# Will this change to a Trainium2 kernel pass its check?

The kernel runs 3 model parts in a row (ast, sdxl, stablelm) on the 8 cores of one Trainium2 chip. It is written with Tile and Bass and kept as a source tree under src/, which a build step joins into one file. The check builds it, runs it in the instruction-level simulator with the race detector on, and compares the outputs with a reference. The source before the change passes.

## The change

~~~diff
--- a/src/sdxl/cross_attention.py
+++ b/src/sdxl/cross_attention.py
@@ -123,7 +123,7 @@
     queries(k, p, lambda: marks.extend([scores(k, p, 0), scores(k, p, 1)]))
     k.stream.window(52)
     k.pe.wait(nc.scalar, k.pe.at)
-    warm = lambda n: k.warm(n, k.arena.banks[1])
+    warm = lambda n, bank=1: k.warm(n, k.arena.banks[bank])
     rows.append(maxima(k, p, 0, marks[1]))
     marks += [scores(k, p, 2), scores(k, p, 3)]
     done.append(probs(k, p, 0, rows[0]))
@@ -135,22 +135,21 @@
     divided = [values(k, p, 0, done[0])]
     rows.append(maxima(k, p, 2, marks[4]))
     warm(1)
-    done.append(probs(k, p, 2, rows[2]))
-    warm(2)
-    divided.append(values(k, p, 1, done[1]))
-    turn(k, p, 0, divided[0])
-    divided.append(values(k, p, 2, done[2]))
     k.loaded("sdxl_b_co", nc.tensor)
     bias, banks = p.wide_of("b_co"), k.arena.banks[0:4]
     cols = [slice(at, at + n) for _, _, at, n in PIECES]
     start = lambda n: seed(k, banks[n], bias[:, cols[n]], (0, p.x[:, cols[n]]))
-    seeds = [start(0)]
-    warm(1)
+    seeds = [start(0), start(1)]
+    done.append(probs(k, p, 2, rows[2]))
+    warm(1, 7)
+    divided.append(values(k, p, 1, done[1]))
+    turn(k, p, 0, divided[0])
+    seeds.append(start(2))
+    divided.append(values(k, p, 2, done[2]))
+    seeds.append(start(3))
+    warm(1, 7)
     turn(k, p, 1, divided[1])
-    seeds += [start(1), start(2)]
-    k.warm(1, k.arena.banks[5])
-    turn(k, p, 2, divided[2])
-    seeds.append(start(3))
     nc.scalar.preload_act_table(ACTF.Gelu_apprx_tanh)
-    project(k, p, "sdxl_co", p.mix_in, PIECES, banks, seeds, [(range(CHUNKS), None)], ready=p.turned)
+    phases, last = [(range(4), None), (range(4, CHUNKS), None)], lambda: turn(k, p, 2, divided[2])
+    project(k, p, "sdxl_co", p.mix_in, PIECES, banks, seeds, phases, meanwhile=last, ready=p.turned)
 
--- a/src/stablelm/heads.py
+++ b/src/stablelm/heads.py
@@ -1,63 +1,71 @@
 from src.common.chip import ARMS, rank_of
 from src.common.dims import ALU, BF16, DIE, HEAD, P
 from src.common.exchange import ENGINES
-from src.stablelm.config import LOCAL, PAIRS, PART, XN_CHUNKS
+from src.stablelm.config import LOCAL, OWN, PAIRS, PART, XN_CHUNKS
 from src.stablelm.weights import NAMES, scaled
 def bias_of(p, name, b):
     n = PAIRS * NAMES.index(name) + b
     return p.bias[:, n : n + 1]
-def project(k, p, name, bank, b):
+def project(k, p, name, bank, b, slots=slice(0, DIE), at=0):
     nc = k.nc
-    bank.claim(nc.tensor)
+    if slots.start == 0 and at == 0:
+        bank.claim(nc.tensor)
     for tally, mark in p.scaled[name]:
         tally.wait(nc.tensor, mark)
-    out = bank.ap[:, :LOCAL].rearrange("p (r n) -> p r n", r=DIE)
+    a, z = (at + OWN * s for s in (slots.start, slots.stop))
+    out = bank.ap[:, a:z].rearrange("p (r n) -> p r n", n=OWN)
     for c in range(XN_CHUNKS):
         w = scaled(k, p, name, c)
-        ins = nc.tensor.matmul(out, lhsT=w[:, b * P : (b + 1) * P], rhs=p.hT_all[:, :, c, :], start=c == 0, stop=c == XN_CHUNKS - 1)
+        ins = nc.tensor.matmul(out, lhsT=w[:, b * P : (b + 1) * P], rhs=p.hT_all[:, slots, c, :], start=c == 0, stop=c == XN_CHUNKS - 1)
     m = k.pe.tick(ins)
-    if b == PAIRS - 1:
+    if b == PAIRS - 1 and slots.stop == DIE:
         for i in range(2):
             k.stream.release(f"lm_{name}{i}", m)
     return m
 def qkv(k, p):
     nc, banks = k.nc, k.arena.banks
     k.dve.wait(nc.vector, p.bias_mark)
-    for tally, mark in (p.h_own, p.got["lm_h"]):
+    for tally, mark in (p.h_own, p.got["lm_pair"]):
         tally.wait(nc.tensor, mark)
-    lag = None
+    places = {"k": banks[3:5], "v": banks[6:8]}
+    own, others = slice(0, DIE // 2), slice(DIE // 2, DIE)
+    def blocks(name, n, slots):
+        for b in range(2 * n, 2 * n + 2):
+            m = project(k, p, name, places[name][n], b, slots, b % 2 * LOCAL)
+        return m
+    for name in "kv":
+        for n in range(2):
+            blocks(name, n, own)
+    tally, mark = p.got["lm_h"]
+    tally.wait(nc.tensor, mark)
+    lags = []
+    for n in range(2):
+        m = blocks("k", n, others)
+        if lags:
+            unite(k, p, *lags.pop(0))
+        lags += [spin(k, p, "k", b, places["k"][n], m, b % 2 * LOCAL) for b in range(2 * n, 2 * n + 2)]
+        bank = places["v"][n]
+        k.pe.wait(nc.scalar, blocks("v", n, others))
+        k.act.tick(nc.scalar.copy(p.vT[:, 2 * n : 2 * n + 2, :].rearrange("p b n -> p (b n)"), bank.ap[:, : 2 * LOCAL]))
+        bank.give(k.act)
+        unite(k, p, *lags.pop(0))
+    v_mark, (lag,) = k.act.at, lags
     for b in range(PAIRS):
-        turned = spin(k, p, "k", b, banks[b % 2])
-        if lag:
-            unite(k, p, *lag)
+        turned = spin(k, p, "q", b, banks[b % 2], project(k, p, "q", banks[b % 2], b))
+        unite(k, p, *lag)
         lag = turned
-    for b in range(PAIRS):
-        bank = banks[4 + b % 2]
-        k.pe.wait(nc.scalar, project(k, p, "v", bank, b))
-        k.act.tick(nc.scalar.copy(p.vT[:, b, :], bank.ap[:, :LOCAL]))
-        bank.give(k.act)
-        if lag:
-            unite(k, p, *lag)
-            lag = None
+        if b == 0:
             far(k, p, "lm_K", p.K[0:HEAD], p.K_far[0:HEAD])
-    v_mark = k.act.at
-    for b in range(PAIRS):
-        turned = spin(k, p, "q", b, banks[b % 2])
-        if b == 0:
             turn_values(k, p, v_mark)
             far(k, p, "lm_V", p.V[:PART], p.V_far[:PART])
-        if lag:
-            unite(k, p, *lag)
-        lag = turned
     p.lag = lag
-def spin(k, p, name, b, bank):
+def spin(k, p, name, b, bank, mark, at=0):
     V, n = k.nc.vector, len(p.united)
-    m = project(k, p, name, bank, b)
-    k.pe.wait(V, m)
+    k.pe.wait(V, mark)
     if n > 1:
         k.pe.wait(V, p.united[n - 2])
     for out, factor in zip(p.turns[n % 2], (p.cos, p.sin)):
-        k.dve.tick(V.scalar_tensor_tensor(out[:], bank.ap[:, :LOCAL], bias_of(p, name, b), factor[:], ALU.add, ALU.mult))
+        k.dve.tick(V.scalar_tensor_tensor(out[:], bank.ap[:, at : at + LOCAL], bias_of(p, name, b), factor[:], ALU.add, ALU.mult))
     bank.give(k.dve)
     p.united.append(0)
     return name, b, n, k.dve.at
@@ -69,10 +77,16 @@
     p.united[n] = k.pe.tick(nc.tensor.matmul(bank.ap[:, :LOCAL], lhsT=p.tables[:, :P], rhs=with_sin[:], start=False, stop=True))
     k.pe.wait(nc.scalar, k.pe.at)
     out = p.K if name == "k" else p.Q
+    for arm in nc.scalar.switch_core_id(n=ARMS):
+        for side in range(2):
+            rows = slice(side * HEAD, (side + 1) * HEAD)
+            dst, src = (t.rearrange("p (a n) -> p a n", a=2) for t in (out[:HEAD, 2 * b + side, :], bank.ap[rows, :LOCAL]))
+            nc.scalar.copy(dst[:, ::-1] if second_pair(arm) else dst, src).then_inc(k.act.sem, 1)
     for side in range(2):
-        rows = slice(side * HEAD, (side + 1) * HEAD)
-        p.turned[name, 2 * b + side] = k.act.tick(nc.scalar.copy(out[:HEAD, 2 * b + side, :], bank.ap[rows, :LOCAL]))
+        p.turned[name, 2 * b + side] = k.act.expect(1)
     bank.give(k.act)
+def second_pair(arm):
+    return rank_of(arm) % DIE >= DIE // 2
 def turn_values(k, p, mark):
     nc, banks = k.nc, k.arena.banks
     k.act.wait(nc.tensor, mark)
@@ -83,8 +97,11 @@
         for b in range(PAIRS):
             ins = nc.tensor.transpose(out[:, b * P : (b + 1) * P], p.vT[:, b, c * PART : (c + 1) * PART], k.ident[:])
         k.pe.wait(eng, k.pe.tick(ins))
-        dst, src = p.V[:PART, c, :, :HEAD], out[:, : PAIRS * P].rearrange("r (h e) -> r h e", e=HEAD)
-        tally.tick(nc.vector.tensor_copy(dst, src) if eng is nc.vector else nc.scalar.copy(dst, src))
+        src = out[:, : PAIRS * P].rearrange("r (h e) -> r h e", e=HEAD)
+        for arm in eng.switch_core_id(n=ARMS):
+            dst = p.V[:PART, 1 - c if second_pair(arm) else c, :, :HEAD]
+            (nc.vector.tensor_copy(dst, src) if eng is nc.vector else nc.scalar.copy(dst, src)).then_inc(tally.sem, 1)
+        tally.expect(1)
         bank.give(tally)
 def far(k, p, name, src, dst):
     pool, ex = k.nc.gpsimd, k.exchange
--- a/src/stablelm/inputs.py
+++ b/src/stablelm/inputs.py
@@ -4,6 +4,8 @@
 from src.common.norm import layer_norm
 from src.stablelm.config import EPS, OWN, OWN_COLS, Y_WIDTH
 BANKS = ((0, 5, False), (5, 10, True))
+def slot(me, rank):
+    return (rank % DIE) ^ (me % DIE & 2)
 def share(k, p, filler):
     nc, ex = k.nc, k.exchange
     odd = slice(1, 96, 2)
@@ -12,13 +14,14 @@
         tally.wait(nc.gpsimd, tally.at)
     flat = lambda t: t.rearrange("p c n -> p (c n)")
     for d in range(1, DIE):
-        ex.send("lm_h", lambda me, to: [(flat(p.hT[:]), flat(p.hT_all[:, me % DIE]))], distances=(d,))
+        ex.send("lm_h" if d > 1 else "lm_pair", lambda me, to: [(flat(p.hT[:]), flat(p.hT_all[:, slot(to, me)]))], distances=(d,))
     k.dve.wait(nc.scalar, k.dve.at)
     k.act.wait(nc.scalar, k.act.at)
     for arm in nc.scalar.switch_core_id(n=ARMS):
-        nc.scalar.copy(flat(p.hT_all[:, rank_of(arm) % DIE]), flat(p.hT[:])).then_inc(k.act.sem, 1)
+        nc.scalar.copy(flat(p.hT_all[:, slot(rank_of(arm), rank_of(arm))]), flat(p.hT[:])).then_inc(k.act.sem, 1)
     p.h_own = k.act, k.act.expect(1)
-    p.got["lm_h"] = ex.got("lm_h")
+    for name in ("lm_pair", "lm_h"):
+        p.got[name] = ex.got(name)
 def residual(k, p):
     nc, ex = k.nc, k.exchange
     pick = k.ident[: 2 * OWN, 1 : 2 * OWN : 2]
--- a/src/stablelm/layer.py
+++ b/src/stablelm/layer.py
@@ -51,7 +51,7 @@
         fold(k, p, "q", c)
     p.scaled["q"] = [(k.dve, k.dve.at), (k.act, k.act.at)]
     add_biases(k, p, bank)
-    k.warm(7, k.arena.banks[3])
+    k.warm(3, k.arena.banks[4])
 def project(k, p):
     k.stream.window(17, k.exchange.left("lm_h"))
     for pt in p.PT:
~~~

## Review

The change reorders bank seeds in cross attention and splits the stablelm K and V projections by rank pairs. What do the lines of src/stablelm/heads.py before the change show about claims, gives and marks of the banks?

~~~text
$ cat -n src/stablelm/heads.py | sed -n '1,80p'
1	from src.common.chip import ARMS, rank_of
2	from src.common.dims import ALU, BF16, DIE, HEAD, P
3	from src.common.exchange import ENGINES
4	from src.stablelm.config import LOCAL, PAIRS, PART, XN_CHUNKS
5	from src.stablelm.weights import NAMES, scaled
6	def bias_of(p, name, b):
7	    n = PAIRS * NAMES.index(name) + b
8	    return p.bias[:, n : n + 1]
9	def project(k, p, name, bank, b):
10	    nc = k.nc
11	    bank.claim(nc.tensor)
12	    for tally, mark in p.scaled[name]:
13	        tally.wait(nc.tensor, mark)
14	    out = bank.ap[:, :LOCAL].rearrange("p (r n) -> p r n", r=DIE)
15	    for c in range(XN_CHUNKS):
16	        w = scaled(k, p, name, c)
17	        ins = nc.tensor.matmul(out, lhsT=w[:, b * P : (b + 1) * P], rhs=p.hT_all[:, :, c, :], start=c == 0, stop=c == XN_CHUNKS - 1)
18	    m = k.pe.tick(ins)
19	    if b == PAIRS - 1:
20	        for i in range(2):
21	            k.stream.release(f"lm_{name}{i}", m)
22	    return m
23	def qkv(k, p):
24	    nc, banks = k.nc, k.arena.banks
25	    k.dve.wait(nc.vector, p.bias_mark)
26	    for tally, mark in (p.h_own, p.got["lm_h"]):
27	        tally.wait(nc.tensor, mark)
28	    lag = None
29	    for b in range(PAIRS):
30	        turned = spin(k, p, "k", b, banks[b % 2])
31	        if lag:
32	            unite(k, p, *lag)
33	        lag = turned
34	    for b in range(PAIRS):
35	        bank = banks[4 + b % 2]
36	        k.pe.wait(nc.scalar, project(k, p, "v", bank, b))
37	        k.act.tick(nc.scalar.copy(p.vT[:, b, :], bank.ap[:, :LOCAL]))
38	        bank.give(k.act)
39	        if lag:
40	            unite(k, p, *lag)
41	            lag = None
42	            far(k, p, "lm_K", p.K[0:HEAD], p.K_far[0:HEAD])
43	    v_mark = k.act.at
44	    for b in range(PAIRS):
45	        turned = spin(k, p, "q", b, banks[b % 2])
46	        if b == 0:
47	            turn_values(k, p, v_mark)
48	            far(k, p, "lm_V", p.V[:PART], p.V_far[:PART])
49	        if lag:
50	            unite(k, p, *lag)
51	        lag = turned
52	    p.lag = lag
53	def spin(k, p, name, b, bank):
54	    V, n = k.nc.vector, len(p.united)
55	    m = project(k, p, name, bank, b)
56	    k.pe.wait(V, m)
57	    if n > 1:
58	        k.pe.wait(V, p.united[n - 2])
59	    for out, factor in zip(p.turns[n % 2], (p.cos, p.sin)):
60	        k.dve.tick(V.scalar_tensor_tensor(out[:], bank.ap[:, :LOCAL], bias_of(p, name, b), factor[:], ALU.add, ALU.mult))
61	    bank.give(k.dve)
62	    p.united.append(0)
63	    return name, b, n, k.dve.at
64	def unite(k, p, name, b, n, ready):
65	    nc, bank, (with_cos, with_sin) = k.nc, k.arena.banks[2 + n % 2], p.turns[n % 2]
66	    k.dve.wait(nc.tensor, ready)
67	    bank.claim(nc.tensor)
68	    nc.tensor.matmul(bank.ap[:, :LOCAL], lhsT=k.ident[:], rhs=with_cos[:], start=True, stop=False)
69	    p.united[n] = k.pe.tick(nc.tensor.matmul(bank.ap[:, :LOCAL], lhsT=p.tables[:, :P], rhs=with_sin[:], start=False, stop=True))
70	    k.pe.wait(nc.scalar, k.pe.at)
71	    out = p.K if name == "k" else p.Q
72	    for side in range(2):
73	        rows = slice(side * HEAD, (side + 1) * HEAD)
74	        p.turned[name, 2 * b + side] = k.act.tick(nc.scalar.copy(out[:HEAD, 2 * b + side, :], bank.ap[rows, :LOCAL]))
75	    bank.give(k.act)
76	def turn_values(k, p, mark):
77	    nc, banks = k.nc, k.arena.banks
78	    k.act.wait(nc.tensor, mark)
79	    for c, (eng, tally) in enumerate(((nc.vector, k.dve), (nc.scalar, k.act))):
80	        bank = banks[6 + c]
~~~

The change also alters the receive slots of hT_all and adds the exchange name lm_pair. What do the lines of src/stablelm/inputs.py show about the send and the own copy?

~~~text
$ cat -n src/stablelm/inputs.py | sed -n '1,80p'
1	from src.common.chip import ARMS, rank_of
2	from src.common.dims import DIE
3	from src.common.heads import token_runs
4	from src.common.norm import layer_norm
5	from src.stablelm.config import EPS, OWN, OWN_COLS, Y_WIDTH
6	BANKS = ((0, 5, False), (5, 10, True))
7	def share(k, p, filler):
8	    nc, ex = k.nc, k.exchange
9	    odd = slice(1, 96, 2)
10	    layer_norm(k, p.y1, EPS, BANKS, None, None, out=p.hT, cols=odd, again=3, filler=filler)
11	    for tally in (k.dve, k.act):
12	        tally.wait(nc.gpsimd, tally.at)
13	    flat = lambda t: t.rearrange("p c n -> p (c n)")
14	    for d in range(1, DIE):
15	        ex.send("lm_h", lambda me, to: [(flat(p.hT[:]), flat(p.hT_all[:, me % DIE]))], distances=(d,))
16	    k.dve.wait(nc.scalar, k.dve.at)
17	    k.act.wait(nc.scalar, k.act.at)
18	    for arm in nc.scalar.switch_core_id(n=ARMS):
19	        nc.scalar.copy(flat(p.hT_all[:, rank_of(arm) % DIE]), flat(p.hT[:])).then_inc(k.act.sem, 1)
20	    p.h_own = k.act, k.act.expect(1)
21	    p.got["lm_h"] = ex.got("lm_h")
22	def residual(k, p):
23	    nc, ex = k.nc, k.exchange
24	    pick = k.ident[: 2 * OWN, 1 : 2 * OWN : 2]
25	    for bank, at, n in zip(k.arena.banks[0:3], (0, 512, 1024), (512, 512, 256)):
26	        bank.claim(nc.tensor)
27	        ins = nc.tensor.matmul(bank.ap[:OWN, :n], lhsT=pick, rhs=p.y1[:, at : at + n], start=True, stop=True)
28	        k.pe.wait(nc.scalar, k.pe.tick(ins))
29	        k.act.tick(nc.scalar.copy(p.x_odd[:, at : at + n], bank.ap[:OWN, :n]))
30	        bank.give(k.act)
31	    k.act.wait(nc.gpsimd, k.act.at)
32	    def plan(me, to):
33	        out, done = [], 0
34	        while done < OWN_COLS:
35	            col = (OWN_COLS * (to % DIE) + done) % Y_WIDTH
36	            n = min(OWN_COLS - done, Y_WIDTH - col)
37	            for row, c, chunk, q in token_runs(0, count=OWN, at=OWN * (me % DIE)):
38	                out.append((p.x_odd[row : row + c, col : col + n], p.xres[q : q + c, chunk, done : done + n]))
39	            done += n
40	        return out
41	    ex.send("lm_x", plan, distances=range(DIE))
42	    p.got["lm_x"] = ex.got("lm_x")
~~~

The heads.py lines showed unite claiming bank 2 + n % 2, and V.scalar_tensor_tensor applying p.cos and p.sin per column before the new swap; inputs.py showed the rank slots. Hazards: rotary columns, shared banks, exchange counts. The rotary table order is open, since slot(to, me) permutes columns and the diff leaves the tables untouched. Which lines of src create p.cos and p.sin, and which use hT_all or lm_h?

~~~text
$ grep -rnE '\bcos\b|\bsin\b|rot_|hT_all|"lm_h"|rank_of\(|\bPART\b|\bLOCAL\b' src
src/sdxl/plan.py:54:        self.hT_all = a.shared("hT_all", [P, 4, CHUNKS, OWN], BF16)
src/schedule.py:71:        if rank_of(arm) == 0:
src/common/section.py:23:        if rank_of(arm) in ranks:
src/common/arena.py:56:    hT_all=(49920, 7680),
src/common/chip.py:10:def rank_of(arm):
src/common/mlp.py:15:    buffer = p.hT_all if buffer is None else buffer
src/common/mlp.py:56:                bank.ap[:, :OWN], lhsT=weights(k, c, names[i], m, j), rhs=p.hT_all[:, 0, j, :], start=n == 0, stop=n == len(p.h_ready) - 1
src/common/mlp.py:84:                            rhs=p.hT_all[:, slots[0] : slots[-1] + 1, j, :],
src/common/exchange.py:35:            me = rank_of(arm)
src/common/exchange.py:54:                idle.append(rank_of(arm))
src/common/exchange.py:58:                if rank_of(arm) in idle:
src/ast/plan.py:64:        self.hTq = self.hT_all = a.shared("ast_hT", [P, DIE, CHUNKS, OWN], BF16)
src/stablelm/config.py:6:LOCAL = 192
src/stablelm/config.py:7:PART = 96
src/stablelm/layer.py:5:from src.stablelm.config import CHUNKS, NEVER, PART, XN_CHUNKS
src/stablelm/layer.py:17:    pool(lambda: nc.gpsimd.memset(p.Q[PART : PART + 1], 1.0))
src/stablelm/layer.py:19:    pool(lambda: nc.gpsimd.memset(p.V_far[PART:P], 0.0))
src/stablelm/layer.py:22:        if rank_of(arm) < DIE:
src/stablelm/layer.py:23:            for n, (t, value) in enumerate(((p.K_far[PART : PART + 1], NEVER), (p.K_far[0:HEAD], 0.0), (p.V_far[:PART], 0.0))):
src/stablelm/layer.py:56:    k.stream.window(17, k.exchange.left("lm_h"))
src/stablelm/layer.py:58:        k.pool.tick(k.nc.gpsimd.memset(pt.ap[PART:P], 0.0))
src/stablelm/inputs.py:15:        ex.send("lm_h", lambda me, to: [(flat(p.hT[:]), flat(p.hT_all[:, me % DIE]))], distances=(d,))
src/stablelm/inputs.py:19:        nc.scalar.copy(flat(p.hT_all[:, rank_of(arm) % DIE]), flat(p.hT[:])).then_inc(k.act.sem, 1)
src/stablelm/inputs.py:21:    p.got["lm_h"] = ex.got("lm_h")
src/stablelm/plan.py:8:from src.stablelm.config import CHUNKS, HEADS, LOCAL, NEVER, OUT, OWN, OWN_COLS, PAIRS, PART, POSITIONS, ROTARY, XN_CHUNKS, Y_WIDTH
src/stablelm/plan.py:29:        self.cos, self.sin = a.kept("lm_cos", [P, LOCAL], BF16), a.kept("lm_sin", [P, LOCAL], BF16)
src/stablelm/plan.py:36:        self.hT_all = a.shared("lm_hT", [P, DIE, XN_CHUNKS, OWN], BF16)
src/stablelm/plan.py:38:        self.mix_all = a.shared("lm_mix_all", [P, DIE, PAIRS, LOCAL], BF16)
src/stablelm/plan.py:39:        self.K_far, self.V_far = a.shared("lm_K_far", [P, HEADS, LOCAL], BF16), a.shared("lm_V_far", [P, 2, HEADS, HEAD + 2], BF16)
src/stablelm/plan.py:40:        self.K, self.Q = (a.shared(n, [P, HEADS, LOCAL], BF16) for n in ("lm_K", "lm_Q"))
src/stablelm/plan.py:42:        self.turns = [(a.shared(f"lm_cos{i}", [P, LOCAL], BF16, tag=f"lm_raw_cos{i}"), a.shared(f"lm_sin{i}", [P, LOCAL], BF16, tag=f"lm_raw_sin{i}")) for i in range(2)]
src/stablelm/plan.py:43:        self.vT = a.shared("lm_vT", [P, PAIRS, LOCAL], BF16)
src/stablelm/plan.py:45:        self.PT = [Slot(a.shared(f"lm_PT{i}", [P, 7 * PART], BF16)[:]) for i in range(2)]
src/stablelm/plan.py:46:        self.mixT = a.shared("lm_mixT", [P, PAIRS, LOCAL], BF16)
src/stablelm/plan.py:58:        for i, key in enumerate(("cos", "sin")):
src/stablelm/plan.py:72:        for t, value in ((p.cos, 0.0), (p.sin, 0.0), (p.anglesT, 1.0)):
src/stablelm/plan.py:99:            first = LOCAL * (rank_of(arm) // DIE)
src/stablelm/plan.py:100:            n = min(LOCAL, POSITIONS - first)
src/stablelm/plan.py:101:            nc.vector.tensor_copy((p.cos, p.sin)[i][:, :n], bank_b.ap[:, first : first + n]).then_inc(k.dve.sem, 1)
src/stablelm/attention.py:2:from src.stablelm.config import HEADS, LOCAL, PAIRS, PART
(83 lines in all)
~~~

The grep placed the table creation in src/stablelm/plan.py, copied at line 101 by positions from LOCAL * (rank // DIE). Do its lines show a table order that depends on the pair of the rank?

~~~text
$ cat -n src/stablelm/plan.py | sed -n '1,80p'
1	import numpy as np
2	from src.common.arena import KEPT, KEPT_PLAN, SHARED, SHARED_PLAN
3	from src.common.chip import ARMS, rank_of
4	from src.common.consts import Columns
5	from src.common.dims import ALU, BF16, DIE, F32, HEAD, P
6	from src.common.stream import Entry, rows
7	from src.common.tally import Slot, Tally
8	from src.stablelm.config import CHUNKS, HEADS, LOCAL, NEVER, OUT, OWN, OWN_COLS, PAIRS, PART, POSITIONS, ROTARY, XN_CHUNKS, Y_WIDTH
9	COLUMN_KEYS = ("g_a", "b_a", "b_q", "b_k", "b_v")
10	def weights(k):
11	    half = CHUNKS // 2
12	    return [Entry(f"lm_{key}{i}", half, rows(k.ins[f"stablelm_w_{key}"], half * i, half)) for key in "vkqo" for i in range(2)]
13	def tables():
14	    t = np.zeros((P, 2 * P), np.float32)
15	    for m in range(P):
16	        e = m % HEAD
17	        if e < ROTARY:
18	            t[m + ROTARY, m] = -1.0
19	        elif e < 2 * ROTARY:
20	            t[m - ROTARY, m] = 1.0
21	        t[e % ROTARY if e < 2 * ROTARY else ROTARY, P + m] = 1.0
22	    return t
23	class Plan:
24	    def __init__(self, k, sdxl):
25	        a = k.arena
26	        self.got, self.y1 = sdxl.got, sdxl.y1
27	        self.cols = self.columns(k)
28	        self.tables = a.kept("lm_tables", [P, 2 * P], BF16)
29	        self.cos, self.sin = a.kept("lm_cos", [P, LOCAL], BF16), a.kept("lm_sin", [P, LOCAL], BF16)
30	        self.masks = a.kept("lm_masks", [P, 2, P], BF16)
31	        self.hT = a.kept("hT", [P, XN_CHUNKS, OWN], BF16, tag="lm_hT_own")
32	        self.shift, self.bias = a.kept("lm_shift", [P, CHUNKS], BF16), a.kept("nmcT", [P, 3 * PAIRS], F32, tag="lm_bias")
33	        self.bias_marks, self.times = {}, {}
34	        self.wv = a.shared("lm_wv", [P, XN_CHUNKS, OWN_COLS], BF16)
35	        self.wk, self.wk_last = a.kept("wide", [P, XN_CHUNKS - 1, OWN_COLS], BF16, tag="lm_wk"), a.kept("onehot", [P, OWN_COLS], BF16, tag="lm_wk9")
36	        self.hT_all = a.shared("lm_hT", [P, DIE, XN_CHUNKS, OWN], BF16)
37	        self.xres = a.shared("lm_xres", [P, 2, OWN_COLS], BF16)
38	        self.mix_all = a.shared("lm_mix_all", [P, DIE, PAIRS, LOCAL], BF16)
39	        self.K_far, self.V_far = a.shared("lm_K_far", [P, HEADS, LOCAL], BF16), a.shared("lm_V_far", [P, 2, HEADS, HEAD + 2], BF16)
40	        self.K, self.Q = (a.shared(n, [P, HEADS, LOCAL], BF16) for n in ("lm_K", "lm_Q"))
41	        self.V = a.shared("lm_V", [P, 2, HEADS, HEAD + 2], BF16)
42	        self.turns = [(a.shared(f"lm_cos{i}", [P, LOCAL], BF16, tag=f"lm_raw_cos{i}"), a.shared(f"lm_sin{i}", [P, LOCAL], BF16, tag=f"lm_raw_sin{i}")) for i in range(2)]
43	        self.vT = a.shared("lm_vT", [P, PAIRS, LOCAL], BF16)
44	        self.mix = a.shared("lm_mix", [P, 2, HEADS, HEAD], BF16)
45	        self.PT = [Slot(a.shared(f"lm_PT{i}", [P, 7 * PART], BF16)[:]) for i in range(2)]
46	        self.mixT = a.shared("lm_mixT", [P, PAIRS, LOCAL], BF16)
47	        self.x_odd = a.shared("lm_x_odd", [OWN, Y_WIDTH], BF16)
48	        self.y = a.shared("lm_y", [P, 2, OWN_COLS], BF16)
49	        self.nmb, self.recs = a.kept("nmb", [P, HEADS, 2], BF16, tag="lm_nmb"), sdxl.maxima[2]
50	        self.rows = [k.nc.dram_tensor(f"y2_{t}", [n, cols], BF16) for t, (_, n, cols) in enumerate(OUT)]
51	        scratch = SHARED + SHARED_PLAN["scratch"][0] + 1024
52	        self.angles = a.put("lm_angles", [P, 2, 3, ROTARY], BF16, scratch)
53	        self.anglesT = a.put("lm_anglesT", [32, 2, POSITIONS], BF16, scratch + 192)
54	    def columns(self, k):
55	        parts = [(key, k.ins[f"stablelm_{key}"][:]) for key in COLUMN_KEYS]
56	        return Columns(k, "lm", KEPT + KEPT_PLAN["cols"][0] + 832, parts, SHARED + SHARED_PLAN["scratch"][0] + 768)
57	    def load_angles(self, k, queue):
58	        for i, key in enumerate(("cos", "sin")):
59	            src = k.ins[f"stablelm_{key}"]
60	            k.side("lm_angles", self.angles[:, i, 0:2, :], src[0 : 2 * P, :].rearrange("(c p) f -> p c f", p=P), queue)
61	            k.side("lm_angles", self.angles[: POSITIONS - 2 * P, i, 2, :], src[2 * P :, :], queue)
62	    def load_table(self, k):
63	        table = k.nc.inline_tensor(tables(), name="lm_table")
64	        k.loads["lm_table"] = Tally(k.tc, "load_lm_table")
65	        k.loads["lm_table"].tick(k.nc.gpsimd.dma_start(out=self.tables[:], in_=table[:]), 16)
66	def constants(k, p, bank_a, bank_b):
67	    nc, pool = k.nc, nc_pool(k)
68	    def columns():
69	        p.cols.turn(bank_b)
70	        first = p.cols.first["b_a"]
71	        p.shift_mark = k.dve.tick(nc.vector.tensor_copy(p.shift[:], p.cols.cols[:, first : first + CHUNKS]))
72	        for t, value in ((p.cos, 0.0), (p.sin, 0.0), (p.anglesT, 1.0)):
73	            k.dve.tick(nc.vector.memset(t[:], value))
74	        k.dve.wait(nc.vector, k.dve.at)
75	        pool(lambda: nc.gpsimd.memset(p.masks[:], 0.0))
76	        for i, sign in ((0, 1), (1, -1)):
77	            pool(
78	                lambda: nc.gpsimd.affine_select(
79	                    out=p.masks[:, i], in_=p.masks[:, i], pattern=[[-sign, P]], compare_op=ALU.is_ge, fill=NEVER, base=0, channel_multiplier=sign
80	                )
~~~

Do the last lines of src/stablelm/plan.py show any per-pair permutation when p.cos and p.sin are copied out of the PSUM bank?

~~~text
$ cat -n src/stablelm/plan.py | sed -n '81,150p'
81	            )
82	    def turn(i):
83	        k.loaded("lm_angles", nc.tensor)
84	        bank_a.claim(nc.tensor)
85	        out = bank_a.ap.bitcast(BF16)
86	        for c in range(3):
87	            n = min(P, POSITIONS - c * P)
88	            ins = nc.tensor.transpose(out[:ROTARY, c * P : c * P + n], p.angles[:n, i, c, :], k.ident[:n, :n])
89	        k.pe.wait(nc.vector, k.pe.tick(ins))
90	        p.turned_mark = k.dve.tick(nc.vector.tensor_copy(p.anglesT[:ROTARY, i, :], out[:ROTARY, :POSITIONS]))
91	        bank_a.give(k.dve)
92	    def spread(i):
93	        k.loaded("lm_table", nc.tensor)
94	        k.dve.wait(nc.tensor, p.turned_mark)
95	        bank_b.claim(nc.tensor)
96	        ins = nc.tensor.matmul(bank_b.ap[:, :POSITIONS], lhsT=p.tables[:32, P:], rhs=p.anglesT[:, i, :], start=True, stop=True)
97	        k.pe.wait(nc.vector, k.pe.tick(ins))
98	        for arm in nc.vector.switch_core_id(n=ARMS):
99	            first = LOCAL * (rank_of(arm) // DIE)
100	            n = min(LOCAL, POSITIONS - first)
101	            nc.vector.tensor_copy((p.cos, p.sin)[i][:, :n], bank_b.ap[:, first : first + n]).then_inc(k.dve.sem, 1)
102	        k.dve.expect(1)
103	        bank_b.give(k.dve)
104	    return [columns, lambda: turn(0), lambda: (spread(0), turn(1)), lambda: spread(1)]
105	def nc_pool(k):
106	    def run(emit):
107	        k.pool.wait(k.nc.gpsimd, k.pool.at)
108	        k.pool.tick(emit())
109	    return run
~~~

plan.py lines 99 to 101 showed the tables copied in plain position order per die with no pair term. The exchange question is open: lm_pair is a new name beside lm_h. How does src/common/exchange.py count arrivals and departures for single distances, and what do got and drain wait for?

~~~text
$ cat -n src/common/exchange.py | sed -n '30,84p'
30	        for d in distances:
31	            self.arrived(ends(d))
32	            self.due[ends(d)] = self.due.get(ends(d), 0) + ENGINES * sum(d in group for _, group in groups)
33	        counts, idle = set(), []
34	        for arm in self.nc.gpsimd.switch_core_id(n=ARMS):
35	            me = rank_of(arm)
36	            transfers = []
37	            for mask, group in groups:
38	                pieces = []
39	                for d in group:
40	                    moves = plan(me, me ^ d)
41	                    end = dict(write_sem=self.arrived(ends(d)).sem, **place_of(arm, me ^ d))
42	                    moves = [m for src, dst in moves for m in cut(src, dst)]
43	                    if near == [d]:
44	                        moves = split(moves)[groups.index((mask, group))]
45	                    elif mask == FAR:
46	                        moves = moves[len(moves) // 2 :] + moves[: len(moves) // 2]
47	                    pieces += [([src], [bass.Dst(dst, **end)]) for src, dst in moves]
48	                if pieces:
49	                    transfers.append(bass.RemoteDMATransfer(dma_engine_mask=mask, pieces=pieces))
50	            if transfers:
51	                self.nc.gpsimd.remote_dma_fused(transfers, local_sem=self.sent(name).sem)
52	                counts.add(ENGINES * len(transfers))
53	            else:
54	                idle.append(rank_of(arm))
55	        assert len(counts) == 1, (name, counts)
56	        if idle:
57	            for arm in self.nc.gpsimd.switch_core_id(n=ARMS):
58	                if rank_of(arm) in idle:
59	                    self.nc.gpsimd.sem_inc(self.sent(name).sem, max(counts))
60	        self.sent(name).expect(counts.pop())
61	    def got(self, name):
62	        return self.arrived(name), self.arrived(name).expect(self.due.pop(name))
63	    def past(self):
64	        k, n = self.k, self.sent("past").at // ENGINES
65	        k.dve.wait(self.nc.gpsimd, k.idle_mark)
66	        self.send("past", lambda me, to: [(k.idle[:32, 0:1], k.token[:, n : n + 1])], distances=(DIE,))
67	        return self.got("past")
68	    def drain(self, *names):
69	        for name, tally in self.departures.items():
70	            if not names or name in names:
71	                tally.wait(self.nc.gpsimd, tally.at)
72	def split(moves):
73	    pairs = len(moves) // 2 * 2
74	    out = [moves[0:pairs:2], moves[1:pairs:2]]
75	    for src, dst in moves[pairs:]:
76	        half = src.shape[0] // 2
77	        out[0].append((src[:half], dst[:half]))
78	        out[1].append((src[half:], dst[half:]))
79	    return out
80	def cut(src, dst):
81	    side = dst if "SB" in str(dst.space) else src
82	    first, n = side.start_partition(), side.shape[0]
83	    edges = [0] + [e for e in range(1, n) if (first + e) % PORTS == 0] + [n]
84	    return [(src[a:z], dst[a:z]) for a, z in zip(edges, edges[1:])]
~~~

The cross attention hazard is open: banks 0 to 3 are seeded earlier than before and a lambda moved into project. What do the lines of src/sdxl/cross_attention.py show about the banks that scores uses?

~~~text
$ cat -n src/sdxl/cross_attention.py | sed -n '1,80p'
1	from src.common.dims import ACTF, ALU, AXIS, BF16, HEAD, OWN, P, SCALE
2	from src.common.norm import layer_norm
3	from src.common.residual import project, seed
4	from src.sdxl import memory
5	from src.sdxl.config import CHUNKS, EPS, HEADS, MEM, NORM_BANKS, PIECES
6	GROUPS = ((0, 4), (4, 4), (8, 2))
7	V_COLS = HEAD + 1
8	def queries(k, p, between):
9	    nc, cols = k.nc, p.cols
10	    g, b = (lambda c: cols.get("g_c", c)), (lambda c: cols.get("b_c", c))
11	    ready = layer_norm(k, p.x, EPS, NORM_BANKS, g, b, filler=lambda: (memory.turn_keys(k, p, k.arena.banks[4:6]), k.warm(6, k.arena.banks[7])))
12	    k.warm(1, k.arena.banks[5])
13	    memory.spread_values(k, p)
14	    for half, bank in enumerate(k.arena.banks[0:2]):
15	        w = k.stream.use(f"sdxl_cq{half}")
16	        bank.claim(nc.tensor)
17	        for n, (c, tally, mark) in enumerate(ready):
18	            tally.wait(nc.tensor, mark)
19	            if (half, n) == (1, CHUNKS // 2):
20	                between()
21	            for j in range(5):
22	                out, lhsT = bank.ap[:, j * OWN : (j + 1) * OWN], w[:, c, j * P : (j + 1) * P]
23	                ins = nc.tensor.matmul(out, lhsT=lhsT, rhs=k.norm.hT[:, c, :], start=(n, j) == (0, 0), stop=n == CHUNKS - 1, skip_group_check=True)
24	        m = k.pe.tick(ins)
25	        k.stream.release(f"sdxl_cq{half}", m)
26	        src = bank.ap[:, : 5 * OWN].rearrange("p (j n) -> p j n", j=5)
27	        for side, (eng, tally) in enumerate(((nc.vector, k.dve), (nc.scalar, k.act))):
28	            rows = slice(side * HEAD, (side + 1) * HEAD)
29	            k.pe.wait(eng, m)
30	            dst = p.q2[rows, 5 * half : 5 * half + 5, side, :]
31	            p.q2_marks[half, side] = tally, tally.tick(nc.scalar.copy(dst, src[rows]) if side else nc.vector.tensor_copy(dst, src[rows]))
32	            bank.give(tally)
33	    k.norm.hT_free = [(k.pe, k.pe.at)]
34	def scores(k, p, n):
35	    nc = k.nc
36	    bank = k.arena.banks[(0, 6)[n % 2]]
37	    for half in range(1 if n < 2 else 2):
38	        for side in range(2):
39	            tally, mark = p.q2_marks[half, side]
40	            tally.wait(nc.tensor, mark)
41	    bank.claim(nc.tensor)
42	    for j in range(4):
43	        pair, side = 2 * n + j // 2, j % 2
44	        k.act.wait(nc.tensor, p.keys_mark)
45	        ins = nc.tensor.matmul(bank.ap[:OWN, j * MEM : (j + 1) * MEM], lhsT=p.q2[:, pair, side, :], rhs=p.KTc[:, pair, :], start=True, stop=True)
46	    k.pe.wait(nc.vector, k.pe.tick(ins))
47	    src = bank.ap[:OWN].rearrange("t (j m) -> t j m", j=4)
48	    k.dve.tick(nc.vector.tensor_reduce(p.nmc[:, 4 * n : 4 * n + 4], src, axis=AXIS.X, op=ALU.max, negate=True))
49	    bank.give(k.dve)
50	    return k.dve.at
51	def maxima(k, p, g, mark):
52	    nc, bank = k.nc, k.arena.banks[7]
53	    first, count = GROUPS[g]
54	    k.dve.wait(nc.tensor, mark)
55	    bank.claim(nc.tensor)
56	    out = bank.ap.bitcast(BF16)[:count, : 2 * OWN]
57	    for side in range(2):
58	        src = p.nmc[:, 2 * first + side : 2 * (first + count) : 2]
59	        ins = nc.tensor.transpose(out[:, side * OWN : (side + 1) * OWN], src, k.ident[:OWN, :OWN])
60	    k.pe.wait(nc.scalar, k.pe.tick(ins))
61	    k.act.tick(nc.scalar.copy(p.nmcT[:count, g, :], out))
62	    bank.give(k.act)
63	    return k.act.at
64	def probs(k, p, g, mark):
65	    nc = k.nc
66	    first, count = GROUPS[g]
67	    k.act.wait(nc.tensor, mark)
68	    marks = []
69	    for half in range(count // 2):
70	        bank = k.arena.banks[2 + half]
71	        bank.claim(nc.tensor)
72	        for j in range(2):
73	            pair = first + 2 * half + j
74	            out = bank.ap[:, j * 2 * OWN : (j + 1) * 2 * OWN]
75	            nc.tensor.matmul(out, lhsT=p.KTc[:, pair, :], rhs=p.q2[:, pair].rearrange("p s n -> p (s n)"), start=True, stop=False)
76	            ins = nc.tensor.matmul(out, lhsT=p.onehot[:, pair - first, :], rhs=p.nmcT[:, g, :], start=False, stop=True)
77	        k.pe.wait(nc.scalar, k.pe.tick(ins))
78	        dst = p.PTc[:, 2 * first + 4 * half : 2 * first + 4 * half + 4, :].rearrange("p h n -> p (h n)")
79	        marks.append(k.act.tick(nc.scalar.activation(dst, bank.ap[:, : 4 * OWN], ACTF.Exp, scale=SCALE)))
80	        bank.give(k.act)
~~~

The old order of the seeds, values and turns stands in the second half of the file. Which bank does each step claim and give there?

~~~text
$ cat -n src/sdxl/cross_attention.py | sed -n '81,158p'
81	    return marks
82	def values(k, p, g, marks):
83	    nc = k.nc
84	    first, count = GROUPS[g]
85	    n, heads = count // 2, slice(2 * first, 2 * (first + count))
86	    banks = k.arena.banks[4 : 4 + n]
87	    for half, bank in enumerate(banks):
88	        k.act.wait(nc.tensor, marks[half])
89	        bank.claim(nc.tensor)
90	        for j in range(4):
91	            h = heads.start + 4 * half + j
92	            ins = nc.tensor.matmul(bank.ap[:OWN, j * V_COLS : (j + 1) * V_COLS], lhsT=p.PTc[:, h, :], rhs=p.Vc[:, h, :V_COLS], start=True, stop=True)
93	    k.pe.wait(nc.vector, k.pe.tick(ins))
94	    src = k.arena.psum[:OWN, 4 : 4 + n, : 4 * V_COLS].rearrange("t b (j e) -> t b j e", j=4)
95	    rec = p.rec[:, heads].rearrange("t (b j) -> t b j", b=n)
96	    k.dve.wait(nc.vector, k.dve.tick(nc.vector.reciprocal(rec, src[:, :, :, HEAD])))
97	    wide, dst = rec.unsqueeze(3).to_broadcast([OWN, n, 4, HEAD]), p.mix_tok[:, heads, :].rearrange("t (b j) e -> t b j e", b=n)
98	    k.dve.tick(nc.vector.tensor_tensor(dst, src[:, :, :, :HEAD], wide, op=ALU.mult))
99	    for bank in banks:
100	        bank.give(k.dve)
101	    return k.dve.at
102	def turn(k, p, g, mark):
103	    nc, bank = k.nc, k.arena.banks[6]
104	    first, count = GROUPS[g]
105	    k.dve.wait(nc.tensor, mark)
106	    bank.claim(nc.tensor)
107	    out = bank.ap.bitcast(BF16)
108	    for j in range(count):
109	        src = p.mix_tok[:, 2 * (first + j) : 2 * (first + j) + 2, :].rearrange("t h e -> t (h e)")
110	        ins = nc.tensor.transpose(out[:, j * OWN : (j + 1) * OWN], src, k.ident[:OWN, :OWN])
111	    k.pe.wait(nc.scalar, k.pe.tick(ins))
112	    src = out[:, : count * OWN].rearrange("e (j t) -> e j t", j=count)
113	    k.act.tick(nc.scalar.copy(p.mix_in[:, first : first + count, :], src))
114	    bank.give(k.act)
115	    for c in range(first, first + count):
116	        p.turned[c] = k.act, k.act.at
117	def cross(k, p):
118	    nc = k.nc
119	    k.pool.wait(nc.tensor, k.pool.at)
120	    p.q2_marks, p.turned, marks, rows, done = {}, {}, [], [], []
121	    for name in HEADS.arrivals():
122	        k.exchange.sent(name).wait(nc.vector, k.exchange.sent(name).at)
123	    queries(k, p, lambda: marks.extend([scores(k, p, 0), scores(k, p, 1)]))
124	    k.stream.window(52)
125	    k.pe.wait(nc.scalar, k.pe.at)
126	    warm = lambda n: k.warm(n, k.arena.banks[1])
127	    rows.append(maxima(k, p, 0, marks[1]))
128	    marks += [scores(k, p, 2), scores(k, p, 3)]
129	    done.append(probs(k, p, 0, rows[0]))
130	    marks.append(scores(k, p, 4))
131	    rows.append(maxima(k, p, 1, marks[3]))
132	    warm(1)
133	    done.append(probs(k, p, 1, rows[1]))
134	    k.dve.wait(nc.tensor, p.spread)
135	    divided = [values(k, p, 0, done[0])]
136	    rows.append(maxima(k, p, 2, marks[4]))
137	    warm(1)
138	    done.append(probs(k, p, 2, rows[2]))
139	    warm(2)
140	    divided.append(values(k, p, 1, done[1]))
141	    turn(k, p, 0, divided[0])
142	    divided.append(values(k, p, 2, done[2]))
143	    k.loaded("sdxl_b_co", nc.tensor)
144	    bias, banks = p.wide_of("b_co"), k.arena.banks[0:4]
145	    cols = [slice(at, at + n) for _, _, at, n in PIECES]
146	    start = lambda n: seed(k, banks[n], bias[:, cols[n]], (0, p.x[:, cols[n]]))
147	    seeds = [start(0)]
148	    warm(1)
149	    turn(k, p, 1, divided[1])
150	    seeds += [start(1), start(2)]
151	    k.warm(1, k.arena.banks[5])
152	    turn(k, p, 2, divided[2])
153	    seeds.append(start(3))
154	    nc.scalar.preload_act_table(ACTF.Gelu_apprx_tanh)
155	    project(k, p, "sdxl_co", p.mix_in, PIECES, banks, seeds, [(range(CHUNKS), None)], ready=p.turned)
~~~

cross_attention.py showed probs of group 2 using bank 2 alone, since count is 2, and turn using bank 6. Whether meanwhile runs before the chunks 8 and 9 is open. What do project and seed in src/common/residual.py show?

~~~text
$ cat -n src/common/residual.py | sed -n '1,70p'
1	from src.common.dims import ALU, F32, OWN
2	from src.common.norm import measure
3	def seed(k, bank, bias, *sources):
4	    nc = k.nc
5	    k.dve.wait(nc.tensor, k.idle_mark)
6	    bank.claim(nc.tensor)
7	    m = k.pe.tick(nc.tensor.matmul(bank.ap[:OWN, : bias.shape[-1]], lhsT=k.ones[:], rhs=bias, start=True, stop=True))
8	    k.pe.wait(nc.vector, m)
9	    for at, x in sources:
10	        out = bank.ap[:OWN, at : at + x.shape[-1]]
11	        k.dve.tick(nc.vector.tensor_tensor(out, out, x, op=ALU.add))
12	    return k.dve.at
13	def accumulate(k, bank, cols, terms):
14	    for lhsT, rhs in terms:
15	        ins = k.nc.tensor.matmul(bank.ap[:OWN, :cols], lhsT=lhsT, rhs=rhs, start=False, stop=True, skip_group_check=True)
16	    return ins
17	def project(k, p, layer, lhs, pieces, banks, seeds, phases, meanwhile=None, ready={}):
18	    nc = k.nc
19	    def part(piece, bank, these):
20	        entry, col, _, cols = piece
21	        w = k.stream.use(f"{layer}{entry}")
22	        def terms():
23	            for c in these:
24	                if c in ready:
25	                    ready[c][0].wait(nc.tensor, ready[c][1])
26	                yield lhs[:, c, :], w[:, c, col : col + cols]
27	        return accumulate(k, bank, cols, terms())
28	    for n, (these, arrival) in enumerate(phases):
29	        last = n == len(phases) - 1
30	        if last and meanwhile:
31	            meanwhile()
32	        if arrival:
33	            arrival[0].wait(nc.tensor, arrival[1])
34	        if last:
35	            break
36	        for piece, bank, mark in zip(pieces, banks, seeds):
37	            k.dve.wait(nc.tensor, mark)
38	            part(piece, bank, these)
39	    for n, (piece, bank, mark) in enumerate(zip(pieces, banks, seeds)):
40	        entry, _, at, cols = piece
41	        k.dve.wait(nc.tensor, mark)
42	        m = k.pe.tick(part(piece, bank, these))
43	        if n + 1 == len(pieces) or pieces[n + 1][0] != entry:
44	            k.stream.release(f"{layer}{entry}", m)
45	        settle(k, p, p.x, bank, at, cols)
46	def settle(k, p, x, bank, at, cols, cuts=()):
47	    nc, m = k.nc, k.pe.at
48	    edges = [at] + [c for c in cuts if at < c < at + cols] + [at + cols]
49	    rounded = x.dtype != F32
50	    if not rounded:
51	        for a, z in zip(edges, edges[1:]):
52	            measure(k, bank.ap[:OWN, a - at : z - at], k.pe, m)
53	        k.dve.wait(nc.scalar, k.dve.at)
54	    k.pe.wait(nc.scalar, m)
55	    p.x_mark = k.act, k.act.tick(nc.scalar.copy(x[:, at : at + cols], bank.ap[:OWN, :cols]))
56	    bank.give(k.act)
57	    k.norm.placed.append((at, *p.x_mark))
58	    if rounded:
59	        for a, z in zip(edges, edges[1:]):
60	            measure(k, x[:, a:z], *p.x_mark)
~~~

residual.py ran meanwhile before the last phase, so the turn of chunks 8 and 9 precedes their use. The readers of p.K, p.Q, p.V and p.turned likely lie in src/stablelm/attention.py, which imports LOCAL and PART according to the grep. What token order do its masks and products assume?

~~~text
$ cat -n src/stablelm/attention.py | sed -n '1,80p'
1	from src.common.dims import ACTF, ALU, AXIS, BF16, HEAD, SCALE
2	from src.stablelm.config import HEADS, LOCAL, PAIRS, PART
3	from src.stablelm.heads import unite
4	from src.stablelm.output import add_pair, share_mix
5	CHUNKS = ((0, 0), (LOCAL, PART), (288, 0), (480, 0))
6	def score(k, p, h, t):
7	    nc, bank = k.nc, k.arena.banks[(0, 1, 5)[(2 * h + t) % 3]]
8	    k.act.wait(nc.tensor, p.turned["q", h])
9	    bank.claim(nc.tensor)
10	    q, near = p.Q[:, h, t * PART : (t + 1) * PART], (t + 1) * PART
11	    nc.tensor.matmul(bank.ap[:PART, :near], lhsT=q, rhs=p.K[:, h, :near], start=True, stop=False)
12	    nc.tensor.matmul(bank.ap[:PART, near - PART : near], lhsT=k.ident[:, :PART], rhs=p.masks[:, 0, :PART], start=False, stop=True)
13	    tally, mark = p.got["lm_K"]
14	    tally.wait(nc.tensor, mark)
15	    ins = nc.tensor.matmul(bank.ap[:PART, near : near + LOCAL], lhsT=q, rhs=p.K_far[:, h, :], start=True, stop=True)
16	    k.pe.wait(nc.vector, k.pe.tick(ins))
17	    k.dve.tick(nc.vector.tensor_reduce(p.nmb[:PART, h, t : t + 1], bank.ap[:PART, : near + LOCAL], axis=AXIS.X, op=ALU.max, negate=True))
18	    bank.give(k.dve)
19	    p.maxima[h] = k.dve.at
20	def row(k, p, h):
21	    nc = k.nc
22	    bank = k.arena.banks[7]
23	    k.dve.wait(nc.tensor, p.maxima[h])
24	    bank.claim(nc.tensor)
25	    out = bank.ap[HEAD : HEAD + 1]
26	    for t in range(2):
27	        ins = nc.tensor.matmul(out[:, t * PART : (t + 1) * PART], lhsT=p.nmb[:PART, h, t : t + 1], rhs=k.ident[:PART, :PART], start=True, stop=True)
28	    k.pe.wait(nc.scalar, k.pe.tick(ins))
29	    p.rows_done[h] = k.act.tick(nc.scalar.copy(p.Q[HEAD : HEAD + 1, h, :], out[:, :LOCAL]))
30	    bank.give(k.act)
31	def probs(k, p, h):
32	    nc, pt = k.nc, p.PT[h % 2]
33	    k.act.wait(nc.tensor, p.rows_done[h])
34	    q, ident, mask = p.Q[:, h, :], k.ident[:, :PART], p.masks[:, 1, :PART]
35	    near, far = k.arena.banks[2 + h % 2], k.arena.banks[4]
36	    near.claim(nc.tensor)
37	    nc.tensor.matmul(near.ap[:PART, :LOCAL], lhsT=p.K[:, h, :PART], rhs=q, start=True, stop=False)
38	    nc.tensor.matmul(near.ap[:PART, :PART], lhsT=ident, rhs=mask, start=False, stop=True)
39	    last = near.ap[:PART, LOCAL : LOCAL + PART]
40	    nc.tensor.matmul(last, lhsT=p.K[:, h, PART:], rhs=q[:, PART:], start=True, stop=False)
41	    ins = nc.tensor.matmul(last, lhsT=ident, rhs=mask, start=False, stop=True)
42	    k.pe.wait(nc.scalar, k.pe.tick(ins))
43	    pt.claim(nc.scalar)
44	    n = LOCAL + PART
45	    k.act.tick(nc.scalar.activation(pt.ap[:PART, :n], near.ap[:PART, :n], ACTF.Exp, scale=SCALE))
46	    near.give(k.act)
47	    far.claim(nc.tensor)
48	    for c in range(2):
49	        ins = nc.tensor.matmul(far.ap[:PART, c * LOCAL : (c + 1) * LOCAL], lhsT=p.K_far[:, h, c * PART : (c + 1) * PART], rhs=q, start=True, stop=True)
50	    k.pe.wait(nc.scalar, k.pe.tick(ins))
51	    p.probs_done[h] = k.act.tick(nc.scalar.activation(pt.ap[:PART, n : n + 2 * LOCAL], far.ap[:PART, : 2 * LOCAL], ACTF.Exp, scale=SCALE))
52	    far.give(k.act)
53	def values(k, p, h):
54	    nc, width = k.nc, HEAD + 1
55	    k.act.wait(nc.tensor, p.probs_done[h])
56	    bank, pt = k.arena.banks[6], p.PT[h % 2]
57	    bank.claim(nc.tensor)
58	    if h == 0:
59	        tally, mark = p.got["lm_V"]
60	        tally.wait(nc.tensor, mark)
61	    for t in range(2):
62	        out = bank.ap[:PART, (2 * (h % 2) + t) * width : (2 * (h % 2) + t + 1) * width]
63	        chunks = [n for n in range(4) if n != 1 or t == 1]
64	        for n in chunks:
65	            col = CHUNKS[n][0] + t * PART - CHUNKS[n][1]
66	            v = (p.V, p.V_far)[n // 2][:, n % 2, h, :width]
67	            ins = nc.tensor.matmul(out, lhsT=pt.ap[:, col : col + PART], rhs=v, start=n == 0, stop=n == chunks[-1])
68	    m = k.pe.tick(ins)
69	    pt.give(k.pe)
70	    if h % 2 == 0:
71	        return
72	    k.pe.wait(nc.vector, m)
73	    b = h // 2
74	    src = bank.ap[:PART, : 4 * width].rearrange("t (h q e) -> t h q e", h=2, q=2)
75	    rec = p.recs[:PART, b % 2, :].rearrange("t (h q) -> t h q", h=2)
76	    k.dve.wait(nc.vector, k.dve.tick(nc.vector.reciprocal(rec, src[:, :, :, HEAD])))
77	    for side in range(2):
78	        wide = rec[:, side, :].unsqueeze(2).to_broadcast([PART, 2, HEAD])
79	        k.dve.tick(nc.vector.tensor_tensor(p.mix[:PART, :, 2 * b + side, :], src[:, side, :, :HEAD], wide, op=ALU.mult))
80	    bank.give(k.dve)
~~~

attention.py assumes position order for K. In reference.py, how are stablelm_cos and stablelm_sin applied?

~~~text
$ grep -rnE 'cos|sin\b|rotary|rope|atol|rtol|toler' reference.py
19:    return {'ast_x': _draw(ks[0], (768, 768), 1.0, 0.0), 'ast_g_a': _draw(ks[1], (2, 768), 0.1, 1.0), 'ast_b_a': _draw(ks[2], (2, 768), 0.1, 0.0), 'ast_w_q': _draw(ks[3], (2, 768, 768), 0.04691, 0.0), 'ast_b_q': _draw(ks[4], (2, 768), 0.1, 0.0), 'ast_w_k': _draw(ks[5], (2, 768, 768), 0.04691, 0.0), 'ast_b_k': _draw(
25:def _turn_stablelm(v, cos, sin):
26:    n = cos.shape[-1]
28:    return jnp.concatenate([lo * cos - hi * sin, hi * cos + lo * sin, rest], axis=-1)
72:def _stablelm(x, g_a, b_a, w_q, b_q, w_k, b_k, w_v, b_v, w_o, cos, sin):
73:    x, g_a, b_a, w_q, b_q, w_k, b_k, w_v, b_v, w_o, cos, sin = (a.astype(jnp.float32) for a in (x, g_a, b_a, w_q, b_q, w_k, b_k, w_v, b_v, w_o, cos, sin))
78:    q = _turn_stablelm(q, cos[:, None, None, :], sin[:, None, None, :])
79:    k = _turn_stablelm(k, cos[:, None, :], sin[:, None, :])
88:def reference(ast_x, ast_g_a, ast_b_a, ast_w_q, ast_b_q, ast_w_k, ast_b_k, ast_w_v, ast_b_v, ast_w_o, ast_b_o, ast_g_m, ast_b_m, ast_w_up, ast_b_up, ast_w_down, ast_b_down, sdxl_mem, sdxl_g_a, sdxl_b_a, sdxl_w_q, sdxl_w_k, sdxl_w_v, sdxl_w_o, sdxl_b_o, sdxl_g_c, sdxl_b_c, sdxl_w_cq, sdxl_w_ck, sdxl_w_cv, sdxl_w_co, 
91:    y2 = _stablelm(jnp.concatenate([y1[1:640:2, :], y1[1:640:2, :768]], axis=1), stablelm_g_a, stablelm_b_a, stablelm_w_q, stablelm_b_q, stablelm_w_k, stablelm_b_k, stablelm_w_v, stablelm_b_v, stablelm_w_o, stablelm_cos, stablelm_sin)
~~~

Are the stablelm_cos and stablelm_sin of reference.py different from position to position?

~~~text
$ cat -n reference.py | sed -n '8,30p'
8	kernel_name = 'stack_ast_sdxl_stablelm'
9	
10	def _draw(key, shape, scale, shift):
11	    return (shift + scale * jax.random.normal(key, shape, jnp.float32)).astype(jnp.bfloat16)
12	
13	def _angles(first, count, width, base):
14	    steps = base ** (-jnp.arange(0, width, 2, dtype=jnp.float32) / width)
15	    return jnp.arange(first, first + count, dtype=jnp.float32)[:, None] * steps[None, :]
16	
17	def setup_inputs():
18	    ks = jax.random.split(jax.random.key(0), 54)
19	    return {'ast_x': _draw(ks[0], (768, 768), 1.0, 0.0), 'ast_g_a': _draw(ks[1], (2, 768), 0.1, 1.0), 'ast_b_a': _draw(ks[2], (2, 768), 0.1, 0.0), 'ast_w_q': _draw(ks[3], (2, 768, 768), 0.04691, 0.0), 'ast_b_q': _draw(ks[4], (2, 768), 0.1, 0.0), 'ast_w_k': _draw(ks[5], (2, 768, 768), 0.04691, 0.0), 'ast_b_k': _draw(ks[6], (2, 768), 0.1, 0.0), 'ast_w_v': _draw(ks[7], (2, 768, 768), 0.036084, 0.0), 'ast_b_v': _draw(ks[8], (2, 768), 0.1, 0.0), 'ast_w_o': _draw(ks[9], (2, 768, 768), 0.072169, 0.0), 'ast_b_o': _draw(ks[10], (2, 768), 0.1, 0.0), 'ast_g_m': _draw(ks[11], (2, 768), 0.1, 1.0), 'ast_b_m': _draw(ks[12], (2, 768), 0.1, 0.0), 'ast_w_up': _draw(ks[13], (2, 768, 3072), 0.036084, 0.0), 'ast_b_up': _draw(ks[14], (2, 3072), 0.1, 0.0), 'ast_w_down': _draw(ks[15], (2, 3072, 768), 0.018042, 0.0), 'ast_b_down': _draw(ks[16], (2, 768), 0.1, 0.0), 'sdxl_mem': _draw(ks[19], (128, 2048), 1.0, 
20	
21	def _ln(v, gain, bias, eps):
22	    c = v - jnp.mean(v, axis=-1, keepdims=True)
23	    return c * jax.lax.rsqrt(jnp.mean(c * c, axis=-1, keepdims=True) + eps) * gain + bias
24	
25	def _turn_stablelm(v, cos, sin):
26	    n = cos.shape[-1]
27	    lo, hi, rest = (v[..., :n].copy(), v[..., n:2 * n].copy(), v[..., 2 * n:].copy())
28	    return jnp.concatenate([lo * cos - hi * sin, hi * cos + lo * sin, rest], axis=-1)
29	
30	def _ast(x, g_a, b_a, w_q, b_q, w_k, b_k, w_v, b_v, w_o, b_o, g_m, b_m, w_up, b_up, w_down, b_down):
~~~

reference.py line 13 defines angles that grow with position, though the line that draws stablelm_cos was cut. Open: the tolerance of the check and acceptance of the negative step in scalar.copy. Does the run show wrong values from the unswapped rotary tables?

## Verdict

1. inputs.py now stores rank r of a die in slot r ^ (me & 2) of hT_all. For K and V, heads.py projects slots 0 and 1 after lm_pair and slots 2 and 3 after lm_h; Q is projected whole after lm_h. On ranks 2, 3, 6 and 7 it swaps the halves of 96 columns when writing K, Q and V.
2. Rotary: before, columns and p.cos and p.sin were both in position order (plan.py 99 to 101). Now spin multiplies swapped columns by unswapped tables on ranks 2, 3, 6 and 7; the swap in unite comes after. On ranks 2 and 3, tokens 0 to 95 get the angles of 96 to 191, and the reverse. There products within one half keep their relative angle; those between halves do not. This likely fires.
3. Arrivals: exchange.py counts per name, so lm_pair and lm_h cannot meet each other's waits. Slots are distinct.
4. Banks 3, 6 and 7: spin and copy give them before unite and turn_values claim them; united[n - 2] is set before each spin that needs it.
5. Cross attention: probs of group 2 uses bank 2, seeded after it; seed claims each bank before it writes to it; meanwhile turns chunks 8 and 9 before the last phase.
6. Open: acceptance of the negative step, count of semaphores, tolerance. The rotary error weighs most: wrong values.

Forecast: wrong values.

## The check

~~~text
tile_stack_ast_sdxl_stablelm.py: 37 modules, 2774 lines
Relative error of output 0 in the simulator: 3.935e-03
Relative error of output 1 in the simulator: 4.765e-03
Relative error of output 2 in the simulator: 2.843e-02
E   AssertionError: relative error 2.843446e-02 > 2e-2 in output 2
E   assert 0.028434464042525216 < 0.02
1 failed
~~~

## Finding the cause

The kernel ran to its end and output 2 has relative error 2.843e-02 above the limit 2e-2, while outputs 0 and 1 are within it. Negative steps were accepted. Does placing the rotary tables in the slot order of each pair bring output 2 below the limit?

The assertion names output 2, with relative error 2.843446e-02 against 2e-2. The change lines of src/stablelm/inputs.py that store into hT_all[:, slot(to, me)] and hT_all[:, slot(rank_of(arm), rank_of(arm))] put ranks 2 and 3 of the die first on ranks 2, 3, 6 and 7. The projected columns of K and Q follow that slot order. spin multiplies them by p.cos and p.sin, which src/stablelm/plan.py lines 98 to 101 fill in position order on every arm. The two halves of 96 columns are swapped back in unite, which is after the multiplication. So on those ranks the tokens meet table columns 96 away from their own, and on ranks 2 and 3 scores between the halves are wrong. Tables with the halves of 96 in the same slot order would match the columns.

~~~diff
--- a/src/stablelm/plan.py
+++ b/src/stablelm/plan.py
@@ -96,10 +96,12 @@
         ins = nc.tensor.matmul(bank_b.ap[:, :POSITIONS], lhsT=p.tables[:32, P:], rhs=p.anglesT[:, i, :], start=True, stop=True)
         k.pe.wait(nc.vector, k.pe.tick(ins))
         for arm in nc.vector.switch_core_id(n=ARMS):
-            first = LOCAL * (rank_of(arm) // DIE)
-            n = min(LOCAL, POSITIONS - first)
-            nc.vector.tensor_copy((p.cos, p.sin)[i][:, :n], bank_b.ap[:, first : first + n]).then_inc(k.dve.sem, 1)
-        k.dve.expect(1)
+            for half in range(2):
+                first = LOCAL * (rank_of(arm) // DIE) + PART * half
+                n = min(PART, POSITIONS - first)
+                at = PART * (1 - half if rank_of(arm) % DIE >= DIE // 2 else half)
+                nc.vector.tensor_copy((p.cos, p.sin)[i][:, at : at + n], bank_b.ap[:, first : first + n]).then_inc(k.dve.sem, 1)
+        k.dve.expect(2)
         bank_b.give(k.dve)
     return [columns, lambda: turn(0), lambda: (spread(0), turn(1)), lambda: spread(1)]
 def nc_pool(k):
~~~

The kernel likely passes: the tables and the columns then share one order on each arm, and the two increments per arm match expect(2). The error of output 2 likely falls well below 2e-2, and outputs 0 and 1 stay at 3.935e-03 and 4.765e-03.

~~~text
tile_stack_ast_sdxl_stablelm.py: 37 modules, 2776 lines
Relative error of output 0 in the simulator: 3.935e-03
Relative error of output 1 in the simulator: 4.765e-03
Relative error of output 2 in the simulator: 5.059e-03
1 passed
~~~

## Why

The changed kernel gave output 2 a relative error of 2.843e-02, above 2e-2. With only the table copy in plan.py changed to slot order, it was 5.059e-03 and the check passed. In these runs, swapped columns with tables in position order failed, while columns and tables in one common order, as before the change and in the version that passed, held.

Read before the verdict: src/stablelm/heads.py:1-80, src/stablelm/inputs.py:1-80, src/stablelm/plan.py:1-80, src/stablelm/plan.py:81-150, src/common/exchange.py:30-84, src/sdxl/cross_attention.py:1-80, src/sdxl/cross_attention.py:81-158, src/common/residual.py:1-70, src/stablelm/attention.py:1-80, reference.py:8-30.
